# Will this change to a Trainium2 kernel pass its check?

The kernel runs 3 model parts in a row (ditl, santa, persimmon) on the 8 cores of one Trainium2 chip. It is written with Tile and Bass and kept as a source tree under src/, which a build step joins into one file. The check builds it, runs it in the instruction-level simulator with the race detector on, and compares the outputs with a reference. The source before the change passes.

## The change

~~~diff
--- a/src/ditl/attention.py
+++ b/src/ditl/attention.py
@@ -9,13 +9,6 @@
     lo, free = 64 * h, 64 - 64 * h
     queries = m.q[:, h, g].rearrange("p r i -> p (r i)")
     keys = m.k[:, h].rearrange("p g r i -> p (g r i)")
-    def score(i):
-        def f(pair, b):
-            q = queries[:, i * 128 : (i + 1) * 128]
-            return nc.tensor.matmul(pair[:, b, :], q, keys[:, b * 512 : (b + 1) * 512], start=True, stop=True)
-        return f
-    def maxima(i):
-        return lambda pair: (pair.rearrange("p b f -> p (b f)"), m.mw[:, index, free + i : free + i + 1])
     def key(j):
         def f(bank):
             last = nc.tensor.matmul(bank, keys[:, j * 128 : (j + 1) * 128], queries, start=True, stop=True)
@@ -47,33 +40,43 @@
         nc.scalar.wait_ge(s.pe.sem, s.pe.up(last))
         s.act.up(nc.scalar.copy(mix[:], t))
         s.free(s.act, mix)
-    return Unit([score(i) for i in range(4)], [maxima(i) for i in range(4)], turn, shift, [key(j) for j in range(8)], weigh, norm, after if h else None)
-def half(env, m, s, g):
-    nc, read = env.nc, []
-    for p in range(2):
-        pair = env.arena.bank(2 * p, 2)
-        for b in range(2):
-            q = m.q[:, 0, 0].rearrange("p r i -> p (r i)")[:, (2 * p + b) * 128 : (2 * p + b + 1) * 128]
-            last = nc.tensor.matmul(pair[:, b, :], q, m.k[:, 0, g].rearrange("p r i -> p (r i)"), start=True, stop=True)
-        nc.vector.wait_ge(s.pe.sem, s.pe.up(last))
-        read.append(s.dve.up(nc.vector.tensor_reduce(out=m.mx[:, g, 2 * p : 2 * p + 2], in_=pair, axis=AX, op=MAX, negate=True)))
-    return read
+    return Unit(turn, shift, [key(j) for j in range(8)], weigh, norm, after if h else None)
+def maxima(env, m, s, g, step, b, i):
+    nc, pair = env.nc, env.arena.bank(2 * (step % 2), 2)
+    flat = lambda t, rows, h, part: t[rows, h, part].rearrange("p r i -> p (r i)")
+    for h in range(2):
+        rows = slice(64 * h, 64 * h + 64)
+        last = nc.tensor.matmul(pair[:, h, :], flat(m.q, rows, h, g)[:, i * 128 : (i + 1) * 128], flat(m.k, rows, h, b), start=True, stop=True)
+    nc.vector.wait_ge(s.pe.sem, s.pe.up(last))
+    return s.dve.up(nc.vector.tensor_reduce(out=m.mx[:, g, b, :, i], in_=pair, axis=AX, op=MAX, negate=True))
+def combine(env, m, s, g):
+    env.nc.vector.wait_ge(s.dve.sem, s.dve.n)
+    for h in range(2):
+        out = m.mw[:, 2 * g + h, 64 - 64 * h : 68 - 64 * h]
+        n = s.dve.up(env.nc.vector.tensor_tensor(out=out, in0=m.mx[:, g, 0, h], in1=m.mx[:, g, 1, h], op=MIN))
+    return n
+def first(env, m, s, b):
+    read = [0, 0]
+    if s.act.n:
+        env.nc.tensor.wait_ge(s.act.sem, s.act.n)
+    for i in range(4):
+        env.nc.tensor.wait_ge(s.dve.sem, read[i % 2])
+        read[i % 2] = maxima(env, m, s, 0, i, b, i)
+    s.free(s.pe, m.q, m.k, *env.arena.banks(0, 2))
+    s.free(s.dve, m.mx, *env.arena.banks(0, 2))
 def early(env, m):
     with section(env, "a_early", 1) as s:
-        half(env, m, s, 0)
-        s.free(s.pe, m.q, m.k, *env.arena.banks(0, 2))
-        s.free(s.dve, m.mx, *env.arena.banks(0, 2))
+        first(env, m, s, 0)
 def run(env, m):
     nc, c = env.nc, env.consts
-    def first(s):
-        read = half(env, m, s, 1)
+    def start(s):
         qkv.last(env, m, s)
-        nc.vector.wait_ge(s.dve.sem, read[1])
-        return read, s.dve.up(nc.vector.tensor_tensor(out=m.mw[:, 0, 64:68], in0=m.mx[:, 0], in1=m.mx[:, 1], op=MIN))
+        return combine(env, m, s, 0)
     with section(env, "a_attention", 1) as s:
         p = Pipeline(env, s, cfg.SCALE)
         late = {(3, 2): lambda: mod.gate(env, m, s, 0, 2, nc.vector)}
-        p.run([unit(env, m, g, h) for g in range(2) for h in range(2)], first, late, lambda bank: warm.half(env, bank))
+        scores = [lambda u=u: maxima(env, m, s, 1, u, u % 2, u // 2) for u in range(8)]
+        p.run([unit(env, m, g, h) for g in range(2) for h in range(2)], start, scores, lambda: combine(env, m, s, 1), late, lambda bank: warm.half(env, bank))
         s.free(s.pe, m.q, m.k, m.v, m.pt, m.mw, m.mixq, c.ident, c.ones, c.blocks, *env.arena.banks(0))
         s.free(s.dve, m.q, m.mw, m.mx, m.rec, m.mixq, c.blocks, *env.arena.banks(0, 2, 6, 7))
         s.free(s.act, m.pt, *env.arena.banks(4, 5), at=max(p.freed))
--- a/src/ditl/layer.py
+++ b/src/ditl/layer.py
@@ -48,7 +48,7 @@
     warm.up(env, 14, 5)
     qkv.first(env, m)
     attention.early(env, m)
-    qkv.second(env, m)
+    qkv.second(env, m, lambda s: attention.first(env, m, s, 1))
     env.stream.behind(m.xt)
     weights.mod(env, 1)
     weights.out(env)
--- a/src/ditl/pipeline.py
+++ b/src/ditl/pipeline.py
@@ -1,9 +1,9 @@
-from src.common.types import ACT, AX, BF16, MAX
+from src.common.types import ACT, BF16
 TURNED = slice(448, 512)
+SCORES = {(0, 0): 0, (0, 2): 1, (0, 4): 2, (0, 6): 3, (1, 0): 4, (1, 1): 5, (1, 3): 6, (1, 5): 7}
 class Unit:
-    def __init__(self, scores, maxima, turn, shift, keys, weigh, norm, after=None):
-        self.scores, self.maxima, self.turn, self.shift = scores, maxima, turn, shift
-        self.keys, self.weigh, self.norm, self.after = keys, weigh, norm, after
+    def __init__(self, turn, shift, keys, weigh, norm, after=None):
+        self.turn, self.shift, self.keys, self.weigh, self.norm, self.after = turn, shift, keys, weigh, norm, after
 class Pipeline:
     def __init__(self, env, s, scale):
         self.env, self.nc, self.s, self.scale = env, env.nc, s, scale
@@ -12,21 +12,9 @@
         self.late = None
     def out(self, k):
         return self.env.arena.bank(6 + k % 2)
-    def score(self, units, k, step):
-        if k >= len(units):
-            return
-        nc, s, unit, i = self.nc, self.s, units[k], step // 2
-        pair = self.env.arena.bank(2 * (i % 2), 2)
-        if step % 2 == 0:
-            nc.tensor.wait_ge(s.dve.sem, self.read[i % 2])
-        last = unit.scores[i](pair, step % 2)
-        if step % 2:
-            nc.vector.wait_ge(s.pe.sem, s.pe.up(last))
-            src, dst = unit.maxima[i](pair)
-            self.read[i % 2] = self.maxed = s.dve.up(nc.vector.tensor_reduce(out=dst, in_=src, axis=AX, op=MAX, negate=True))
     def turn(self, unit, k):
         nc, s, t = self.nc, self.s, self.out(k)[:, TURNED].bitcast(BF16)
-        nc.tensor.wait_ge(s.dve.sem, self.maxed)
+        nc.tensor.wait_ge(s.dve.sem, self.maxed[k // 2])
         nc.tensor.wait_ge(s.act.sem, self.copied)
         nc.vector.wait_ge(s.pe.sem, s.pe.up(unit.turn(t)))
         self.ready = s.dve.up(unit.shift(t))
@@ -38,12 +26,10 @@
             nc.vector.wait_ge(s.pe.sem, s.pe.up(last))
             unit.norm(s, self.out(k))
             self.late = (unit, self.out(k), s.dve.n) if unit.after else None
-    def run(self, units, first, steps, idle):
+    def run(self, units, start, scores, combine, steps, idle):
         nc, s = self.nc, self.s
-        self.read, self.maxed = first(s)
+        self.maxed = [start(s), None]
         self.turn(units[0], 0)
-        for step in range(2):
-            self.score(units, 1, step)
         before, normed = None, [0, 0]
         for k, unit in enumerate(units):
             if k:
@@ -62,14 +48,19 @@
                     nc.tensor.wait_ge(s.act.sem, self.copied)
                     idle(6 + (k + 1) % 2)
                     self.turn(units[k + 1], k + 1)
-                self.score(units, k + 1 + (j > 5), (j + 2) % 8)
+                if (k, j) in SCORES:
+                    step = SCORES[k, j]
+                    nc.tensor.wait_ge(s.dve.sem, self.read[step % 2])
+                    self.read[step % 2] = scores[step]()
+                    if step == 7:
+                        self.maxed[1] = combine()
                 if before:
                     self.weigh(units, *before)
                     normed[before[0] % 2] = s.dve.n if before[1] == 7 else normed[before[0] % 2]
                 before = (k, j, self.freed[b])
                 if (k, j) in steps:
                     steps[k, j]()
-                elif k + 1 == len(units):
+                elif k > 1:
                     idle(0)
                 if j == 2 and self.late:
                     late, bank, count = self.late
--- a/src/ditl/plan.py
+++ b/src/ditl/plan.py
@@ -35,7 +35,7 @@
     "mw": ([128, 4, 128], BF16, A + 54 * KB + 256),
     "mixq": ([128, 8, 128], BF16, A + 55 * KB + 256),
     "rec": ([128, 4, 4], F32, A + 57 * KB + 256),
-    "mx": ([128, 2, 4], F32, A + 57 * KB + 320),
+    "mx": ([128, 2, 2, 2, 4], F32, A + 57 * KB + 320),
     "mix0": ([128, 512], BF16, A + 58 * KB),
     "mix1": ([128, 512], BF16, A + 59 * KB),
     **{f"mixes{g}": ([128, 8, 64], BF16, A + (60 + g) * KB) for g in range(2)},
--- a/src/ditl/qkv.py
+++ b/src/ditl/qkv.py
@@ -8,7 +8,6 @@
 def prepare(env, m):
     nc = env.nc
     for h, lo in ((0, 64), (1, 0)):
-        nc.vector.memset(m.q[lo : lo + 64, h], 0.0)
         nc.vector.memset(m.k[lo : lo + 64, h], 1.0)
     nc.vector.memset(m.mw[:], 0.0)
 def fold(env, m, which):
@@ -58,10 +57,12 @@
                 s.act.up(nc.scalar.activation(out, src, ACT.Identity, bias=bias))
         for up in {nc.vector: s.dve, nc.scalar: s.act}[engines[0]], {nc.vector: s.dve, nc.scalar: s.act}[engines[1]]:
             s.free(up, (m.q, m.k)[i], *self.env.arena.banks(b))
-    def values(self, b):
+    def values(self, b, between=None):
         nc, m, s, c, ps = self.nc, self.m, self.s, self.env.consts, self.env.arena.bank(b)
         nc.tensor.matmul(ps.rearrange("p (j f) -> p j f", j=4), c.ones[0:1, :], m.vrow[:].unsqueeze(1).broadcast_to([1, 4, 128]), start=True, stop=False, skip_group_check=True)
         for j in range(4):
+            if j == 2 and between:
+                between(s)
             for k in range(8):
                 for r in range(2):
                     last = nc.tensor.matmul(ps[64 * r : 64 * r + 64, 128 * j : 128 * j + 128], self.xs[:, 2 * j + r, k, :], m.wf[:, V, k, :], start=False, stop=k == 7, skip_group_check=True)
@@ -80,12 +81,12 @@
         half.turned(Q, 1, (nc.vector, nc.scalar))
         half.values(4)
         free(env, m, s, m.xs0, (0, 4))
-def second(env, m):
+def second(env, m, between):
     nc = env.nc
     with section(env, "a_qkv1", 0) as s:
         half = Half(env, m, s, 1)
-        half.turned(K, 5, (nc.vector, nc.scalar))
-        half.values(6)
+        half.turned(K, 5, (nc.scalar, nc.scalar))
+        half.values(6, between)
         free(env, m, s, m.xs1, (5, 6))
 def last(env, m, s):
     half = Half(env, m, s, 1)
~~~

## Review

The diff moves score maxima out of Pipeline into attention.maxima, and drops the memset of m.q in qkv.prepare. From the qkv hunks of the diff: which rows of m.q and m.k does each step write, on which engine, and where does values count PE?

~~~text
$ cat -n src/ditl/qkv.py | sed -n '1,80p'
1	from src.common.section import section
2	from src.common.types import ACT, ADD, MUL
3	from src.ditl import mod
4	Q, K, V = range(3)
5	def load(env, m):
6	    for i, n in enumerate("qkv"):
7	        env.nc.sync.dma_start(out=m.b3[:, i, :], in_=env.ins[f"ditl_b_{n}"][:].unsqueeze(0))
8	def prepare(env, m):
9	    nc = env.nc
10	    for h, lo in ((0, 64), (1, 0)):
11	        nc.vector.memset(m.q[lo : lo + 64, h], 0.0)
12	        nc.vector.memset(m.k[lo : lo + 64, h], 1.0)
13	    nc.vector.memset(m.mw[:], 0.0)
14	def fold(env, m, which):
15	    nc, a, c, w = env.nc, env.arena, env.consts, env.stream.get("a_qkv")
16	    with section(env, "a_fold", which) as s:
17	        ps = a.bank(6)
18	        mod.first_columns(env, m, s, ps)
19	        ready = s.dve.n
20	        nc.scalar.wait_ge(s.dve.sem, ready)
21	        for k in range(8):
22	            scale = m.cols[:, k : k + 1]
23	            if k < 5:
24	                nc.vector.wait_ge(s.dve.sem, ready)
25	                s.dve.up(nc.vector.tensor_scalar(out=m.wf[:, :, k, :], in0=w[:, :, k, :], scalar1=scale, scalar2=None, op0=MUL))
26	            else:
27	                s.act.up(nc.scalar.activation(m.wf[:, :, k, :], w[:, :, k, :], ACT.Copy, scale=scale))
28	        nc.tensor.wait_ge(s.dve.sem, ready)
29	        for i in (Q, K):
30	            col = ps[:, 16 + i : 17 + i]
31	            for k in range(8):
32	                nc.tensor.matmul(col, w[:, i, k, :], m.sh[:, k : k + 1], start=k == 0, stop=False)
33	            nc.tensor.matmul(col, m.b3[0:1, i, :], c.ones[0:1, 0:1], start=False, stop=True)
34	        row = ps[0:1, 128:256]
35	        for k in range(8):
36	            nc.tensor.matmul(row, m.sh[:, k : k + 1], w[:, V, k, :], start=k == 0, stop=False)
37	        nc.vector.wait_ge(s.pe.sem, s.pe.up(nc.tensor.matmul(row, c.ones[0:1, 0:1], m.b3[0:1, V, :], start=False, stop=True)))
38	        s.dve.up(nc.vector.tensor_copy(m.qkb[:], ps[:, 16:18]))
39	        s.dve.up(nc.vector.tensor_copy(m.vrow[:], row))
40	        s.free(s.pe, w, m.z0, m.sh, m.b3, c.ones, *a.banks(6))
41	        s.free(s.dve, w, m.sh, m.cols, m.bm1, m.wf, m.qkb, m.vrow, *a.banks(6))
42	        s.free(s.act, w, m.cols, m.wf)
43	class Half:
44	    def __init__(self, env, m, s, g):
45	        self.env, self.m, self.s, self.g, self.nc, self.xs = env, m, s, g, env.nc, (m.xs0, m.xs1)[g]
46	    def turned(self, i, b, engines):
47	        nc, m, s, ps = self.nc, self.m, self.s, self.env.arena.bank(b)
48	        for k in range(8):
49	            last = nc.tensor.matmul(ps, m.wf[:, i, k, :], self.xs[:, :, k, :], start=k == 0, stop=k == 7)
50	        n = s.pe.up(last)
51	        for h, eng in enumerate(engines):
52	            rows = slice(64 * h, 64 * h + 64)
53	            out, src, bias = (m.q, m.k)[i][rows, h, self.g].rearrange("p r i -> p (r i)"), ps[rows], m.qkb[rows, i : i + 1]
54	            eng.wait_ge(s.pe.sem, n)
55	            if eng is nc.vector:
56	                s.dve.up(nc.vector.tensor_scalar_add(out, src, bias))
57	            else:
58	                s.act.up(nc.scalar.activation(out, src, ACT.Identity, bias=bias))
59	        for up in {nc.vector: s.dve, nc.scalar: s.act}[engines[0]], {nc.vector: s.dve, nc.scalar: s.act}[engines[1]]:
60	            s.free(up, (m.q, m.k)[i], *self.env.arena.banks(b))
61	    def values(self, b):
62	        nc, m, s, c, ps = self.nc, self.m, self.s, self.env.consts, self.env.arena.bank(b)
63	        nc.tensor.matmul(ps.rearrange("p (j f) -> p j f", j=4), c.ones[0:1, :], m.vrow[:].unsqueeze(1).broadcast_to([1, 4, 128]), start=True, stop=False, skip_group_check=True)
64	        for j in range(4):
65	            for k in range(8):
66	                for r in range(2):
67	                    last = nc.tensor.matmul(ps[64 * r : 64 * r + 64, 128 * j : 128 * j + 128], self.xs[:, 2 * j + r, k, :], m.wf[:, V, k, :], start=False, stop=k == 7, skip_group_check=True)
68	        nc.scalar.wait_ge(s.pe.sem, s.pe.up(last))
69	        s.act.up(nc.scalar.copy(m.v[:, 4 * self.g : 4 * self.g + 4, :, 0:64], ps.rearrange("p (j h f) -> p j h f", j=4, h=2)))
70	        s.free(s.act, m.v, *self.env.arena.banks(b))
71	def free(env, m, s, xs, banks):
72	    s.free(s.pe, m.wf, xs, m.vrow, env.consts.ones, *env.arena.banks(*banks))
73	    s.free(s.dve, m.qkb)
74	    s.free(s.act, m.qkb)
75	def first(env, m):
76	    nc = env.nc
77	    with section(env, "a_qkv0", 0) as s:
78	        half = Half(env, m, s, 0)
79	        half.turned(K, 0, (nc.vector, nc.scalar))
80	        half.turned(Q, 1, (nc.vector, nc.scalar))
~~~

m.q rows 64h to 64h+63 of head h are written at lines 53 to 58; the other 64 rows got zeros at line 11, which the diff removes, while m.k keeps ones there. Values at lines 61 to 70 count PE once, at line 68. From the attention hunk: do turn and shift in unit write all of those other rows of m.q before key and the remaining matmuls read them?

~~~text
$ cat -n src/ditl/attention.py | sed -n '1,80p'
1	from src.ditl.pipeline import Pipeline, Unit
2	from src.common import warm
3	from src.common.section import section
4	from src.common.types import AX, BF16, MAX, MIN, MUL
5	from src.ditl import config as cfg
6	from src.ditl import mod, qkv
7	def unit(env, m, g, h):
8	    nc, c, index = env.nc, env.consts, 2 * g + h
9	    lo, free = 64 * h, 64 - 64 * h
10	    queries = m.q[:, h, g].rearrange("p r i -> p (r i)")
11	    keys = m.k[:, h].rearrange("p g r i -> p (g r i)")
12	    def score(i):
13	        def f(pair, b):
14	            q = queries[:, i * 128 : (i + 1) * 128]
15	            return nc.tensor.matmul(pair[:, b, :], q, keys[:, b * 512 : (b + 1) * 512], start=True, stop=True)
16	        return f
17	    def maxima(i):
18	        return lambda pair: (pair.rearrange("p b f -> p (b f)"), m.mw[:, index, free + i : free + i + 1])
19	    def key(j):
20	        def f(bank):
21	            last = nc.tensor.matmul(bank, keys[:, j * 128 : (j + 1) * 128], queries, start=True, stop=True)
22	            return last, bank, m.pt[:, index % 2, j, :]
23	        return f
24	    def turn(t):
25	        return nc.tensor.transpose(t, m.mw[:, index, :], c.ident[:])
26	    def shift(t):
27	        out = queries[free : free + 64].rearrange("p (b f) -> p b f", b=4)
28	        src = t[free : free + 64].unsqueeze(1).broadcast_to([64, 4, 128])
29	        return nc.vector.tensor_tensor(out=out, in0=src, in1=c.blocks[free : free + 64], op=MUL)
30	    def weigh(j, bank):
31	        for i in range(4):
32	            last = nc.tensor.matmul(bank[:, 65 * i : 65 * i + 65], m.pt[:, index % 2, j, i * 128 : (i + 1) * 128], m.v[:, j, h, :],
33	                                    start=j == 0 and i == 0, stop=j == 7, skip_group_check=True)
34	        return last
35	    def norm(s, bank):
36	        out = bank[:, 0:260].rearrange("p (t f) -> p t f", t=4)
37	        rec = m.rec[:, index, :]
38	        n = s.dve.up(nc.vector.reciprocal(rec, out[:, :, 64]))
39	        nc.vector.wait_ge(s.dve.sem, n)
40	        s.dve.up(nc.vector.tensor_tensor(out=m.mixq[:, 4 * g : 4 * g + 4, lo : lo + 64], in0=out[:, :, 0:64],
41	                                         in1=rec.unsqueeze(2).broadcast_to([128, 4, 64]), op=MUL))
42	    def after(s, bank, n):
43	        t, mix = bank.bitcast(BF16)[:, 0:512], (m.mix0, m.mix1)[g]
44	        nc.tensor.wait_ge(s.dve.sem, n)
45	        for i in range(4):
46	            last = nc.tensor.transpose(t[:, i * 128 : (i + 1) * 128], m.mixq[:, 4 * g + i, :], c.ident[:])
47	        nc.scalar.wait_ge(s.pe.sem, s.pe.up(last))
48	        s.act.up(nc.scalar.copy(mix[:], t))
49	        s.free(s.act, mix)
50	    return Unit([score(i) for i in range(4)], [maxima(i) for i in range(4)], turn, shift, [key(j) for j in range(8)], weigh, norm, after if h else None)
51	def half(env, m, s, g):
52	    nc, read = env.nc, []
53	    for p in range(2):
54	        pair = env.arena.bank(2 * p, 2)
55	        for b in range(2):
56	            q = m.q[:, 0, 0].rearrange("p r i -> p (r i)")[:, (2 * p + b) * 128 : (2 * p + b + 1) * 128]
57	            last = nc.tensor.matmul(pair[:, b, :], q, m.k[:, 0, g].rearrange("p r i -> p (r i)"), start=True, stop=True)
58	        nc.vector.wait_ge(s.pe.sem, s.pe.up(last))
59	        read.append(s.dve.up(nc.vector.tensor_reduce(out=m.mx[:, g, 2 * p : 2 * p + 2], in_=pair, axis=AX, op=MAX, negate=True)))
60	    return read
61	def early(env, m):
62	    with section(env, "a_early", 1) as s:
63	        half(env, m, s, 0)
64	        s.free(s.pe, m.q, m.k, *env.arena.banks(0, 2))
65	        s.free(s.dve, m.mx, *env.arena.banks(0, 2))
66	def run(env, m):
67	    nc, c = env.nc, env.consts
68	    def first(s):
69	        read = half(env, m, s, 1)
70	        qkv.last(env, m, s)
71	        nc.vector.wait_ge(s.dve.sem, read[1])
72	        return read, s.dve.up(nc.vector.tensor_tensor(out=m.mw[:, 0, 64:68], in0=m.mx[:, 0], in1=m.mx[:, 1], op=MIN))
73	    with section(env, "a_attention", 1) as s:
74	        p = Pipeline(env, s, cfg.SCALE)
75	        late = {(3, 2): lambda: mod.gate(env, m, s, 0, 2, nc.vector)}
76	        p.run([unit(env, m, g, h) for g in range(2) for h in range(2)], first, late, lambda bank: warm.half(env, bank))
77	        s.free(s.pe, m.q, m.k, m.v, m.pt, m.mw, m.mixq, c.ident, c.ones, c.blocks, *env.arena.banks(0))
78	        s.free(s.dve, m.q, m.mw, m.mx, m.rec, m.mixq, c.blocks, *env.arena.banks(0, 2, 6, 7))
79	        s.free(s.act, m.pt, *env.arena.banks(4, 5), at=max(p.freed))
80	        s.free(s.act, *env.arena.banks(6, 7))
~~~

Lines 43 to 70 of qkv.py show writes of m.q and m.k. From the pipeline hunks: what are self.read, self.copied, self.freed and self.maxed at the start, and which bank and wait stands before each score matmul and turn?

~~~text
$ cat -n src/ditl/pipeline.py | sed -n '1,80p'
1	from src.common.types import ACT, AX, BF16, MAX
2	TURNED = slice(448, 512)
3	class Unit:
4	    def __init__(self, scores, maxima, turn, shift, keys, weigh, norm, after=None):
5	        self.scores, self.maxima, self.turn, self.shift = scores, maxima, turn, shift
6	        self.keys, self.weigh, self.norm, self.after = keys, weigh, norm, after
7	class Pipeline:
8	    def __init__(self, env, s, scale):
9	        self.env, self.nc, self.s, self.scale = env, env.nc, s, scale
10	        self.read, self.freed = [0, 0], [0, 0]
11	        self.tiles = self.copied = 0
12	        self.late = None
13	    def out(self, k):
14	        return self.env.arena.bank(6 + k % 2)
15	    def score(self, units, k, step):
16	        if k >= len(units):
17	            return
18	        nc, s, unit, i = self.nc, self.s, units[k], step // 2
19	        pair = self.env.arena.bank(2 * (i % 2), 2)
20	        if step % 2 == 0:
21	            nc.tensor.wait_ge(s.dve.sem, self.read[i % 2])
22	        last = unit.scores[i](pair, step % 2)
23	        if step % 2:
24	            nc.vector.wait_ge(s.pe.sem, s.pe.up(last))
25	            src, dst = unit.maxima[i](pair)
26	            self.read[i % 2] = self.maxed = s.dve.up(nc.vector.tensor_reduce(out=dst, in_=src, axis=AX, op=MAX, negate=True))
27	    def turn(self, unit, k):
28	        nc, s, t = self.nc, self.s, self.out(k)[:, TURNED].bitcast(BF16)
29	        nc.tensor.wait_ge(s.dve.sem, self.maxed)
30	        nc.tensor.wait_ge(s.act.sem, self.copied)
31	        nc.vector.wait_ge(s.pe.sem, s.pe.up(unit.turn(t)))
32	        self.ready = s.dve.up(unit.shift(t))
33	    def weigh(self, units, k, j, n):
34	        nc, s, unit = self.nc, self.s, units[k]
35	        nc.tensor.wait_ge(s.act.sem, n)
36	        last = unit.weigh(j, self.out(k))
37	        if j == 7:
38	            nc.vector.wait_ge(s.pe.sem, s.pe.up(last))
39	            unit.norm(s, self.out(k))
40	            self.late = (unit, self.out(k), s.dve.n) if unit.after else None
41	    def run(self, units, first, steps, idle):
42	        nc, s = self.nc, self.s
43	        self.read, self.maxed = first(s)
44	        self.turn(units[0], 0)
45	        for step in range(2):
46	            self.score(units, 1, step)
47	        before, normed = None, [0, 0]
48	        for k, unit in enumerate(units):
49	            if k:
50	                nc.tensor.wait_ge(s.act.sem, self.freed[self.tiles % 2])
51	                idle(4 + self.tiles % 2)
52	            nc.tensor.wait_ge(s.dve.sem, self.ready)
53	            for j in range(8):
54	                b = self.tiles % 2
55	                self.tiles += 1
56	                nc.tensor.wait_ge(s.act.sem, self.freed[b])
57	                last, src, dst = unit.keys[j](self.env.arena.bank(4 + b))
58	                nc.scalar.wait_ge(s.pe.sem, s.pe.up(last))
59	                self.freed[b] = s.act.up(nc.scalar.activation(dst, src, ACT.Exp, scale=self.scale))
60	                if j == 7 and k + 1 < len(units):
61	                    nc.tensor.wait_ge(s.dve.sem, normed[(k + 1) % 2])
62	                    nc.tensor.wait_ge(s.act.sem, self.copied)
63	                    idle(6 + (k + 1) % 2)
64	                    self.turn(units[k + 1], k + 1)
65	                self.score(units, k + 1 + (j > 5), (j + 2) % 8)
66	                if before:
67	                    self.weigh(units, *before)
68	                    normed[before[0] % 2] = s.dve.n if before[1] == 7 else normed[before[0] % 2]
69	                before = (k, j, self.freed[b])
70	                if (k, j) in steps:
71	                    steps[k, j]()
72	                elif k + 1 == len(units):
73	                    idle(0)
74	                if j == 2 and self.late:
75	                    late, bank, count = self.late
76	                    late.after(s, bank, count)
77	                    self.late, self.copied = None, s.act.n
78	        self.weigh(units, *before)
79	        for _ in range(6):
80	            idle(0)
~~~

Line 80 of qkv.py is inside the section a_qkv0, at its Q step. From the diff hunk on second and last: what does last write to m.q for half 1, on which bank, engine and count?

~~~text
$ cat -n src/ditl/qkv.py | sed -n '78,100p'
78	        half = Half(env, m, s, 0)
79	        half.turned(K, 0, (nc.vector, nc.scalar))
80	        half.turned(Q, 1, (nc.vector, nc.scalar))
81	        half.values(4)
82	        free(env, m, s, m.xs0, (0, 4))
83	def second(env, m):
84	    nc = env.nc
85	    with section(env, "a_qkv1", 0) as s:
86	        half = Half(env, m, s, 1)
87	        half.turned(K, 5, (nc.vector, nc.scalar))
88	        half.values(6)
89	        free(env, m, s, m.xs1, (5, 6))
90	def last(env, m, s):
91	    half = Half(env, m, s, 1)
92	    half.turned(Q, 7, (env.nc.scalar, env.nc.scalar))
93	    s.free(s.pe, m.wf, m.xs1)
94	    s.free(s.act, m.qkb)
~~~

qkv.py has section imported from src.common.section, s.pe, s.dve and s.act counted with up, and s.dve read with n. From that import: where are up, n and free defined?

~~~text
$ grep -rnE . src/common/section.py
1:from contextlib import contextmanager
2:ENGINES = ("pe", "act", "dve", "pool", "sp")
3:class Count:
4:    def __init__(self, sem):
5:        self.sem, self.n = sem, 0
6:    def up(self, inst, by=1):
7:        inst.then_inc(self.sem, by)
8:        self.n += by
9:        return self.n
10:class Section:
11:    def __init__(self, sems, done):
12:        self.done = done
13:        for name, sem in zip(ENGINES, sems):
14:            setattr(self, name, Count(sem))
15:    def free(self, count, *tensors, at=None):
16:        self.done.setdefault((count.sem, count.n if at is None else at), []).extend(t[:] for t in tensors)
17:@contextmanager
18:def section(env, name, which=0):
19:    done = {}
20:    s = Section(env.sems[which], done)
21:    with env.tc.tile_critical(name=name, done=done):
22:        yield s
23:        for e in ENGINES:
24:            c = getattr(s, e)
25:            if c.n:
26:                done.setdefault((c.sem, c.n), [])
~~~

Section.py lines 3 to 26 hold counts and a done dict. Shift lines 27 to 29 write rows free to free+63, all 512 columns, closing the memset. Open: ACT writing q half 1 (last, line 92) against maxima at (0, 0), with PE's wait on freed before key 0 being for 0; mx bytes; partition base 64; section entry; banks. From section line 21: what documents the inner ordering of tile_critical?

~~~text
$ grep -rnE tile_critical docs
(library or docs, not printed)
~~~

The lines read give m.mx no address beyond the diff hunk of plan.py, which puts it at A + 57 KB + 320 and enlarges it. From that hunk: which tensors lie between A + 50 KB and A + 60 KB, and does any start inside the 128 bytes that 2*2*2*4 values of 4 bytes need?

~~~text
$ grep -rnE 'A \+ 5[0-9] \* KB|A \+ [0-9]+ \* KB|"q"|"k"|"qkb"|F32, A' src/ditl/plan.py
5:    "xn": ([128, 1024], BF16, A + 6 * KB),
8:    **{f"gate{i}": ([128, 512], F32, A + (68 + 4 * i) * KB) for i in range(2)},
9:    "work": ([128, 64], F32, A + 8 * KB),
10:    "own": ([128, 32], F32, A + 8 * KB + 256),
11:    "cond": ([1, 128], BF16, A + 40 * KB),
12:    "th": ([1, 128], F32, A + 41 * KB),
13:    "srow": ([1, 128], BF16, A + 42 * KB),
14:    "sc": ([128, 1], BF16, A + 8 * KB + 448),
15:    "cols": ([128, 48], F32, A + 8 * KB + 480),
16:    "bmod": ([128, 64], F32, A + 8 * KB + 672),
17:    "rows": ([64, 128], BF16, A + 9 * KB + 32),
18:    "part0": ([16, 128], BF16, A + 9 * KB + 288),
19:    "part1": ([32, 128], BF16, A + 9 * KB + 544),
20:    "pt": ([128, 2, 8, 512], BF16, A + 12 * KB),
21:    "xs0": ([128, 8, 8, 64], BF16, A + 12 * KB),
22:    "xs1": ([128, 8, 8, 64], BF16, A + 20 * KB),
24:    "wf": ([128, 3, 8, 128], BF16, A + 28 * KB),
25:    "xt": ([128, 2, 8, 64], BF16, A + 34 * KB),
26:    "sh": ([128, 8], BF16, A + 36 * KB),
27:    "bm1": ([128, 2, 8], BF16, A + 36 * KB + 32),
28:    "qkb": ([128, 2], F32, A + 36 * KB + 64),
29:    "b3": ([1, 3, 128], BF16, A + 36 * KB + 128),
30:    "vrow": ([1, 128], BF16, A + 36 * KB + 896),
31:    "brow": ([128, 1024], BF16, A + 76 * KB),
32:    "q": ([128, 2, 2, 8, 64], BF16, A + 44 * KB),
33:    "k": ([128, 2, 2, 8, 64], BF16, A + 48 * KB),
34:    "v": ([128, 8, 2, 65], BF16, A + 52 * KB),
35:    "mw": ([128, 4, 128], BF16, A + 54 * KB + 256),
36:    "mixq": ([128, 8, 128], BF16, A + 55 * KB + 256),
37:    "rec": ([128, 4, 4], F32, A + 57 * KB + 256),
38:    "mx": ([128, 2, 4], F32, A + 57 * KB + 320),
39:    "mix0": ([128, 512], BF16, A + 58 * KB),
40:    "mix1": ([128, 512], BF16, A + 59 * KB),
43:    "z0": ([8, 2048], BF16, A + 84 * KB),
44:    "z1": ([8, 4096], BF16, A + 88 * KB),
~~~

The pipeline lines place wait_ge calls between the engines inside the section. From the open question on ACT and PE over m.q: what do the pages on the simulator and its race detector say about accesses that merely happen at different times without a wait?

~~~text
$ grep -rnE '[Rr]ace|happens.before|vector clock' docs
(library or docs, not printed)
~~~

The detector grep did not show the rule. The docs grep pointed to 02-tile.md lines 118 to 140 on critical bodies; mx needs 128 bytes from +320 to +448 and mix0 starts 1 KB-aligned at 58 KB, so it fits. From that pointer: what orders accesses inside the section?

~~~text
$ cat -n docs/trainium-docs/programming-models/02-tile.md | sed -n '116,176p'
(library or docs, not printed)
~~~

From the open question whether an access that nothing orders is reported even when simulated times are apart: which lines of the library's files mention a race detector?

~~~text
$ grep -rnE 'race_detect|RaceDetector|race detector|data race|race condition|RaceCondition' lib/concourse
(library or docs, not printed)
~~~

The tile page, lines 118 and 169, leaves the order between the instructions of a body to the kernel's own waits and drains. The lib grep pointed to race_detector.pyi lines 41 to 112. From that: does the detector use clocks over waits rather than simulated time, and which exceptions cover SBUF reads and PSUM banks?

~~~text
$ cat -n lib/concourse/race_detector.pyi | sed -n '36,115p'
(library or docs, not printed)
~~~

Tile page line 171 names row tiles into one PSUM bank as unordered; maxima puts h 0 and 1 in separate banks but counts PE only after h 1. From that line: what do the docs say on completion order of matmuls in different row tiles?

~~~text
$ grep -rnE 'row tile|row-tile|row group|tile_position' docs/trainium-docs/engines
(library or docs, not printed)
~~~

The pyi names engine clocks and bank conflicts but does not show how RaceDetector orders waits. The tensor-engine grep shows that row tiles can run concurrently and advises a PSUM bank for each, which maxima gives; completion order of the two tiles was not shown and stays open. At (0, 0) the wait on ACT is for 0, so the read of m.q half 1 is unordered. Does the check report it?

## Verdict

1. The change takes maxima per key half with 64 contraction rows, and starts group 1 scores at (0, 0), interleaved with unit 0.
2. In qkv.last (qkv.py 92, 53 to 58) ACT writes both heads of m.q half 1, ACT counts 1 and 2. Its wait is on PE; no wait on ACT by PE follows there.
3. Before, group 1 was first scored for unit 2, at k=0, j=6, after PE waits on freed (pipeline.py 56) with counts above 2. Half 1's early maxima read m.q half 0.
4. Now start has only last and combine. turn(0) waits for copied = 0; shift waits for PE; key 0 waits for freed[0] = 0. At (0, 0) maxima waits for DVE read[0] = 0, then PE reads m.q[rows, h, 1]. Nothing orders it after ACT. From (0, 2) freed[0] = 3 covers it.
5. Tile adds no waits between the instructions of a critical body (02-tile.md 118) and leaves their order to the kernel (169), so the gap stays. This weighs most.
6. Memset of m.q: shift (attention.py 27 to 29) fills those 64 rows, 512 columns, before the keys; closed.
7. mx ends at 57 KB + 448, before mix0 at 58 KB. K half 1 by ACT is waited for in attention.first. combine(1) at (1, 5) precedes turn(2) at (1, 7).
8. Row tiles use separate banks; their completion order against the one PE count stays open.

Forecast: data race.

## The check

~~~text
tile_stack_ditl_santa_persimmon.py: 50 modules, 2236 lines
E   concourse.bass_interp.WorkerRaceCondition: Worker process crashed during simulation: 1 (exit code 1), 2 (exit code 1), 3 (exit code 1), 4 (exit code 1), 5 (exit code 1), 6 (exit code 1), 7 (exit code 1), 8 (exit code 1)
E   Worker 1 raised bass_rust.RaceCondition: Single-core race (core 0)
E   READ(timed_kernel/a_q_144) without proper synchronization with prior op WRITE(timed_kernel/a_q_144) which is Activation instruction #19, but this READ is only synchronized with Activation instructions through #18.
E   Prior Instruction I-844 : ACT Activation wait:S[DVE_88]>=8 out=[dt.bfloat16@timed_kernel/a_q_144_set+512:[[2048, 64], [1, 512]]] in=[dt.float32@bank7_set:[[512, 64], [1, 512]], dt.float32@timed_kernel/a_qkb_140_set:[[2, 64], [1, 1]], 1, 0] func=ActivationFunctionType.Identity  update:S[act1]++1 layer=timed_kernel
E   Current Instruction I-861 :  PE Matmult wait:S[dve1]>=13 out=[dt.float32@pair0_set:[[1024, 128], [1, 512]]] in=[dt.bfloat16@timed_kernel/a_k_145_set:[[2048, 64], [1, 512]], dt.bfloat16@timed_kernel/a_q_144_set+512:[[2048, 64], [1, 128]]] start_tensor_calc=True stop_tensor_calc=True tile_size=(64, 128) tile_position=(0, 0)  layer=timed_kernel
E   Prior WRITE AP: PhysicalAccessPattern(ap=[[2048, 64], [1, 512]], offset=512, dtype=dt.bfloat16, dynamic_ap_info=None, memref='timed_kernel/a_q_144', memsetref='timed_kernel/a_q_144_set', shape_register=None, bass_ap=None)
E   Current READ AP: PhysicalAccessPattern(ap=[[2048, 64], [1, 128]], offset=512, dtype=dt.bfloat16, dynamic_ap_info=None, memref='timed_kernel/a_q_144', memsetref='timed_kernel/a_q_144_set', shape_register=None, bass_ap=None)
E   Shadow view of prior WRITE:611
E   Shadow view of current READ:614
E   Prior Instruction Traceback:
E     File "test_sim_stack_ditl_santa_persimmon.py", line 1161, in test_tile_stack_ditl_santa_persimmon
E       _rtest()
E     File "test_sim_stack_ditl_santa_persimmon.py", line 867, in test_tile_stack_ditl_santa_persimmon
E       _ret = tile_stack_ditl_santa_persimmon_kernel(tc, ins, outs)
E     File "src/main.py:25, in tile_stack_ditl_santa_persimmon_kernel
E       schedule__run(env)
E     File "src/schedule.py:5, in schedule__run
E       ditl_layer__run(env, santa_layer__load, persimmon_weights__keys)
E     File "src/ditl/layer.py:29, in ditl_layer__run
E       ditl_layer__attention_half(env, cc, load_next)
E     File "src/ditl/layer.py:59, in ditl_layer__attention_half
E       ditl_attention__run(env, m)
E     File "src/ditl/attention.py:79, in ditl_attention__run
E       p.run([ditl_attention__unit(env, m, g, h) for g in range(2) for h in range(2)], start, scores, lambda: ditl_attention__combine(env, m, s, 1), late, lambda bank: common_warm__half(env, bank))
E     File "src/ditl/pipeline.py:31, in run
E       self.maxed = [start(s), None]
E     File "src/ditl/attention.py:73, in start
E       ditl_qkv__last(env, m, s)
E     File "src/ditl/qkv.py:93, in ditl_qkv__last
E       half.turned(ditl_qkv__Q, 7, (env.nc.scalar, env.nc.scalar))
E     File "src/ditl/qkv.py:57, in turned
E       s.act.up(nc.scalar.activation(out, src, common_types__ACT.Identity, bias=bias))
E   Current Instruction Traceback:
E     File "test_sim_stack_ditl_santa_persimmon.py", line 1161, in test_tile_stack_ditl_santa_persimmon
E       _rtest()
E     File "test_sim_stack_ditl_santa_persimmon.py", line 867, in test_tile_stack_ditl_santa_persimmon
E       _ret = tile_stack_ditl_santa_persimmon_kernel(tc, ins, outs)
E     File "src/main.py:25, in tile_stack_ditl_santa_persimmon_kernel
E       schedule__run(env)
E     File "src/schedule.py:5, in schedule__run
...
E     File "src/ditl/attention.py:49, in ditl_attention__maxima
E       last = nc.tensor.matmul(pair[:, h, :], flat(m.q, rows, h, g)[:, i * 128 : (i + 1) * 128], flat(m.k, rows, h, b), start=True, stop=True)
E   caused by RuntimeError: in instruction I-861: OpDebugInfo(OpDebugInfoData { op_name: None, tensorizer_id: None, filename: Some("tile_stack_ditl_santa_persimmon.py"), lineno: Some(598), bass_funcname: Some("ditl_attention__maxima"), kernel_name: Some("test_tile_stack_ditl_santa_persimmon:timed_kernel"), 
E   (The other workers' errors are in this exception's `raised`, and on stderr.)
1 failed
~~~

## Finding the cause

The check reports it: PE instruction I-861 reads a_q_144 after ACT I-844 writes it, offset 512, with PE synchronized with Activation only through #18. That names the read and write forecast. Does setting both freed counts to the ACT count after start, so that PE waits before key 0, remove the race, and does the rest of the check pass?

The message names a RaceCondition on a_q_144. The write is I-844, an ACT Identity activation from bank 7 issued by qkv.last through qkv.py line 57; the read is I-861, a PE matmul in attention.maxima, line 49, at offset 512, which is half 1 of m.q for head 0. In Pipeline.run, start issues qkv.last, whose two activations bring s.act.n to 2. Turn waits for copied = 0, and key 0 waits for freed[0] = 0. The call at (0, 0) then waits on DVE alone. The change set this off with the entry (0, 0): 0 in SCORES, which moves the first read of half 1 ahead of the first PE wait on a later ACT count. The patch sets freed to the ACT count after start, so the wait before key 0 covers both activations.

~~~diff
--- a/src/ditl/pipeline.py
+++ b/src/ditl/pipeline.py
@@ -29,6 +29,7 @@
     def run(self, units, start, scores, combine, steps, idle):
         nc, s = self.nc, self.s
         self.maxed = [start(s), None]
+        self.freed = [s.act.n, s.act.n]
         self.turn(units[0], 0)
         before, normed = None, [0, 0]
         for k, unit in enumerate(units):
~~~

The race on a_q_144 should go, since PE waits for ACT count 2 before key 0 and so before maxima at (0, 0). The wait cannot block, because both activations depend on PE matmuls issued earlier. The check likely passes; the remaining doubt is the completion order of the two row tiles.

~~~text
tile_stack_ditl_santa_persimmon.py: 50 modules, 2237 lines
Relative error of output 0 in the simulator: 2.437e-03
Relative error of output 1 in the simulator: 4.868e-03
Relative error of output 2 in the simulator: 5.099e-03
1 passed
~~~

## Why

In src/ditl/attention.py, start calls qkv.last, whose two ACT activations write half 1 of m.q. The changed Pipeline.run in src/ditl/pipeline.py issues the first group 1 scores at (0, 0), where PE had waited on the ACT semaphore only for copied and freed[0], both 0. The check raised RaceCondition on a_q_144: the read by matmul I-861 was not synchronized with the write by activation I-844. With both freed counts set to s.act.n after start, PE waits for count 2 before key 0, and the check passed.

In these versions, the first PE score read of half 1 of m.q held where PE had earlier waited for an ACT count covering qkv.last's writes, before the change and after the patch, and failed at (0, 0) without such a wait.

Read before the verdict: src/ditl/qkv.py:1-80, src/ditl/attention.py:1-80, src/ditl/pipeline.py:1-80, src/ditl/qkv.py:78-100, docs/trainium-docs/programming-models/02-tile.md:116-176, lib/concourse/race_detector.pyi:36-115.
